# Will this change to a Trainium2 kernel pass its check?

The kernel runs 3 model parts in a row (bertb, ebf, cerebras) on the 8 cores of one Trainium2 chip. It is written with Tile and Bass and kept as a source tree under src/, which a build step joins into one file. The check builds it, runs it in the instruction-level simulator with the race detector on, and compares the outputs with a reference. The source before the change passes.

## The change

~~~diff
--- a/src/common/features.py
+++ b/src/common/features.py
@@ -10,7 +10,7 @@
         done = {(self.filled, tiles): reads, (self.emptied, tiles): [*reads, *(b[:] for b in self.banks)]}
         for end, tile in writes.items():
             done.setdefault((self.emptied, end), []).append(tile)
-        with self.ctx.tc.tile_critical(name="features", sync_engine=nc.scalar.engine, done=done):
+        with self.ctx.tc.tile_critical(name="features", sync_engine=nc.tensor.engine, done=done):
             section = SimpleNamespace(ins=self.ctx.tc.active_crit_inst)
             for m in range(tiles):
                 if m >= ring:
--- a/src/schedule.py
+++ b/src/schedule.py
@@ -52,8 +52,9 @@
     b_proj.run(ctx, "A")
     b_ffn.down(ctx, "B")
     stage(ctx)
+    b_ffn.up(ctx, "A")
     e_norm.gather(ctx, ctx.mem["b.yB"])
-    b_ffn.up(ctx, "A")
+    stage(ctx)
     b_ffn.down(ctx, "A")
     stage(ctx)
 def ebf(ctx):
@@ -66,6 +67,7 @@
     e_norm.all_tokens(ctx)
     e_local.expand(ctx, 1)
     e_local.center(ctx)
+    stage(ctx)
     last = e_local.expand(ctx, 0)
     norms.tables(ctx, last)
     normed = e_local.normalize(ctx)
~~~

## Review

The diff changes the sync_engine of the features section, moves b_ffn.up before e_norm.gather, and adds two stage calls in src/schedule.py. What do stage, ebf and the order around both hunks look like in this file?

~~~text
$ cat -n src/schedule.py | sed -n '1,80p'
1	from contextlib import ExitStack
2	from src.bertb import attention as b_att, ffn as b_ffn, loads as b_loads, output as b_out, plan as b_plan, proj as b_proj, qkv as b_qkv
3	from src.cerebras import attention as c_att, ffn as c_ffn, loads as c_loads, norm as c_norm, pick as c_pick, plan as c_plan, proj as c_proj, qkv as c_qkv
4	from src.common import consts, norms
5	from src.common.arena import Arena
6	from src.common.context import Ctx
7	from src.common.order import stage
8	from src.common.stream import Stream
9	from src.ebf import attention as e_att, consts as e_consts, ffn as e_ffn, loads as e_loads, local as e_local, merge as e_merge, norm as e_norm, plan as e_plan, qkv as e_qkv
10	STAGES = (*b_plan.STAGES, *e_plan.STAGES, *c_plan.STAGES)
11	def buffers():
12	    return [*consts.buffers(STAGES[0], STAGES[-1]), *b_plan.buffers(), *e_plan.buffers(), *c_plan.buffers()]
13	def run(tc, ins, outs):
14	    with ExitStack() as stack:
15	        mem = Arena(tc, stack, buffers(), STAGES)
16	        ctx = Ctx(tc, {k: v[:] for k, v in ins.items()}, [o[:] for o in outs], mem, tc.nc.partition_id())
17	        ctx.stream = Stream(ctx)
18	        ctx.consts = consts.Consts(ctx)
19	        bert(ctx)
20	        ebf(ctx)
21	        cerebras(ctx)
22	def bert(ctx):
23	    b_loads.first(ctx)
24	    b_qkv.prepare(ctx)
25	    b_loads.second(ctx)
26	    e_loads.vectors(ctx)
27	    c_loads.vectors(ctx)
28	    ctx.share["b.cols"].convert(ctx, "act")
29	    norms.tables(ctx)
30	    b_loads.third(ctx)
31	    e_loads.w_in(ctx, 1)
32	    b_qkv.run(ctx)
33	    stage(ctx)
34	    b_att.run(ctx)
35	    stage(ctx)
36	    for part in "BA":
37	        b_proj.send(ctx, part)
38	    stage(ctx)
39	    for name in ("e.cols", "t.cols", "c.cols"):
40	        ctx.share[name].convert(ctx)
41	    e_consts.early(ctx)
42	    e_consts.edges_of_gathered(ctx)
43	    stage(ctx)
44	    landed = b_proj.arrived(ctx, "A")
45	    e_loads.w_in(ctx, 0, landed)
46	    e_loads.projections(ctx, landed)
47	    e_loads.output(ctx, landed)
48	    b_proj.run(ctx, "B")
49	    stage(ctx)
50	    b_ffn.up(ctx, "B")
51	    stage(ctx)
52	    b_proj.run(ctx, "A")
53	    b_ffn.down(ctx, "B")
54	    stage(ctx)
55	    e_norm.gather(ctx, ctx.mem["b.yB"])
56	    b_ffn.up(ctx, "A")
57	    b_ffn.down(ctx, "A")
58	    stage(ctx)
59	def ebf(ctx):
60	    e_norm.own_window(ctx)
61	    landed = e_norm.edges(ctx)
62	    e_qkv.prepare(ctx)
63	    e_loads.bias(ctx, landed)
64	    e_loads.merge(ctx, landed)
65	    e_loads.ffn(ctx, landed)
66	    e_norm.all_tokens(ctx)
67	    e_local.expand(ctx, 1)
68	    e_local.center(ctx)
69	    last = e_local.expand(ctx, 0)
70	    norms.tables(ctx, last)
71	    normed = e_local.normalize(ctx)
72	    e_qkv.run(ctx)
73	    stage(ctx)
74	    e_consts.local_diagonals(ctx, normed)
75	    e_att.run(ctx)
76	    stage(ctx)
77	    e_att.send(ctx)
78	    e_consts.merge_diagonals(ctx)
79	    e_local.convolve(ctx)
80	    e_local.project(ctx)
~~~

Lines 54-58 and 66-69 give the order around both hunks: up A, gather, stage, down A after the change, and a stage between e_local.center and e_local.expand(ctx, 0). Where is stage defined, and where else is it used?

~~~text
$ grep -rnE 'stage|STAGES|tile_critical|active_crit_inst' src
src/ebf/plan.py:4:STAGES = ("e.x", "e.in", "e.qkv", "e.att", "e.conv", "e.mix", "e.merge", "e.up", "e.down")
src/schedule.py:7:from src.common.order import stage
src/schedule.py:10:STAGES = (*b_plan.STAGES, *e_plan.STAGES, *c_plan.STAGES)
src/schedule.py:12:    return [*consts.buffers(STAGES[0], STAGES[-1]), *b_plan.buffers(), *e_plan.buffers(), *c_plan.buffers()]
src/schedule.py:15:        mem = Arena(tc, stack, buffers(), STAGES)
src/schedule.py:33:    stage(ctx)
src/schedule.py:35:    stage(ctx)
src/schedule.py:38:    stage(ctx)
src/schedule.py:43:    stage(ctx)
src/schedule.py:49:    stage(ctx)
src/schedule.py:51:    stage(ctx)
src/schedule.py:54:    stage(ctx)
src/schedule.py:58:    stage(ctx)
src/schedule.py:73:    stage(ctx)
src/schedule.py:76:    stage(ctx)
src/schedule.py:83:    stage(ctx)
src/schedule.py:93:    stage(ctx)
src/common/arena.py:22:def assign(bufs, stages):
src/common/arena.py:23:    at = {s: i for i, s in enumerate(stages)}
src/common/arena.py:50:    def __init__(self, tc, stack, bufs, stages):
src/common/arena.py:51:        self.offsets = assign(bufs, stages)
src/common/stream.py:11:        with tc.tile_critical(name=f"load{self.turn}", done={(sem, 16 * len(pieces)): [tile[:]]}):
src/common/stream.py:12:            section = tc.active_crit_inst
src/common/order.py:7:def stage(ctx):
src/common/attention.py:60:        with self.ctx.tc.tile_critical(name=f"{self.name}_attention", sync_engine=self.nc.vector.engine, done=done):
src/common/features.py:13:        with self.ctx.tc.tile_critical(name="features", sync_engine=nc.scalar.engine, done=done):
src/common/features.py:14:            section = SimpleNamespace(ins=self.ctx.tc.active_crit_inst)
src/common/attention_twice.py:52:        with self.ctx.tc.tile_critical(name="attention_twice", sync_engine=self.nc.vector.engine, done=done):
src/cerebras/plan.py:4:STAGES = ("c.x", "c.qkv", "c.att", "c.proj", "c.norm", "c.up", "c.down", "c.out")
src/bertb/plan.py:4:STAGES = ("b.in", "b.qkv", "b.att", "b.mix", "b.up", "b.down")
~~~

The list shows stage defined at src/common/order.py:7, and the features section at src/common/features.py:13, beside three other tile_critical sections. What does stage order in src/common/order.py?

~~~text
$ cat -n src/common/order.py | sed -n '1,50p'
1	from concourse import mybir
2	def depend(ctx, later, earlier, sync):
3	    kind = mybir.DependencyClass.Sync if sync else mybir.DependencyClass.NoSync
4	    ctx.tc.add_manual_dep(later, earlier.name, mybir.DependencyInfo(kind, mybir.DependencyReason.DATA), reason="order of the queues and links")
5	def follow(ctx, later, earlier, sync=True):
6	    depend(ctx, later.ins, earlier.ins, sync)
7	def stage(ctx):
8	    ctx.tc.no_sync_barrier()
~~~

The grep shows the features section at src/common/features.py:13, where sync_engine moves from nc.scalar.engine to nc.tensor.engine. Which engines run inside this section, and which semaphores do they wait on and increment?

~~~text
$ cat -n src/common/features.py | sed -n '1,60p'
1	from types import SimpleNamespace
2	from src.common.matmul import accumulate
3	from src.common.types import P
4	class Features:
5	    def __init__(self, ctx, name, tiles, width, banks):
6	        self.ctx, self.tiles, self.banks = ctx, tiles, [ctx.mem.bank(b, (P, width)) for b in banks]
7	        self.filled, self.emptied = (ctx.tc.alloc_semaphore(f"{name}_{s}") for s in ("filled", "emptied"))
8	    def run(self, terms, act, reads, writes):
9	        nc, tiles, ring = self.ctx.nc, self.tiles, len(self.banks)
10	        done = {(self.filled, tiles): reads, (self.emptied, tiles): [*reads, *(b[:] for b in self.banks)]}
11	        for end, tile in writes.items():
12	            done.setdefault((self.emptied, end), []).append(tile)
13	        with self.ctx.tc.tile_critical(name="features", sync_engine=nc.scalar.engine, done=done):
14	            section = SimpleNamespace(ins=self.ctx.tc.active_crit_inst)
15	            for m in range(tiles):
16	                if m >= ring:
17	                    nc.tensor.wait_ge(self.emptied, m - ring + 1)
18	                accumulate(nc, self.banks[m % ring][:], terms(m)).then_inc(self.filled, 1)
19	            for m in range(tiles):
20	                nc.scalar.wait_ge(self.filled, m + 1)
21	                act(m, self.banks[m % ring][:]).then_inc(self.emptied, 1)
22	        return section
~~~

stage is tc.no_sync_barrier (order.py:8). In features.py:15-21 the tensor engine fills banks and waits on emptied, and scalar waits on filled and increments emptied. Where are sync_engine, tile_critical and no_sync_barrier in the library?

~~~text
$ grep -rnE 'sync_engine|no_sync_barrier|def tile_critical' lib/concourse
(library or docs, not printed)
~~~

The grep points to lib/concourse/tile_rust.pyi:823-824 for no_sync_barrier and 849-851 for tile_critical. What do the comments there say about the barrier and the entry wait by sync_engine?

~~~text
$ cat -n lib/concourse/tile_rust.pyi | sed -n '812,885p'
(library or docs, not printed)
~~~

The stub comment says that, within one basic block, the barrier orders earlier trace before later trace on all engines and adds no waits; inside a tile_critical body it has no effect, and a strict barrier behind it ends it for any loop, branch or block() that follows that strict barrier. The lines did not show what the entry sync_engine covers. Where do the docs speak of a critical section and its sync_engine?

~~~text
$ grep -rnE 'sync_engine|tile_critical|critical section' docs
(library or docs, not printed)
~~~

The grep points to docs/trainium-docs/programming-models/02-tile.md:118-140 for critical sections, which treat a section with done separately. How do these lines treat a section with done?

~~~text
$ cat -n docs/trainium-docs/programming-models/02-tile.md | sed -n '114,174p'
(library or docs, not printed)
~~~

02-tile.md:118-164 treats sections with done apart from those without. features.py:6 takes banks from ctx.mem.bank, and schedule.py:15 makes mem an Arena. How does Arena place and order shared bytes and banks?

~~~text
$ cat -n src/common/arena.py | sed -n '1,80p'
1	from dataclasses import dataclass
2	from random import Random
3	from src.common.types import BF16, F32, P, size_of
4	SBUF_BYTES = 212_800
5	BANK_BYTES = 2048
6	TRIES = 400
7	BANKS = 8
8	@dataclass(frozen=True)
9	class Buf:
10	    name: str
11	    free: tuple
12	    first: str
13	    last: str
14	    dtype: object = BF16
15	    parts: int = P
16	    @property
17	    def nbytes(self):
18	        n = size_of(self.dtype)
19	        for f in self.free:
20	            n *= f
21	        return -(-n // 32) * 32
22	def assign(bufs, stages):
23	    at = {s: i for i, s in enumerate(stages)}
24	    spans = {b.name: (at[b.first], at[b.last]) for b in bufs}
25	    assert len(spans) == len(bufs) and all(a <= b for a, b in spans.values())
26	    order, dice, worst = sorted(bufs, key=lambda b: (-b.nbytes, b.name)), Random(1), None
27	    for _ in range(TRIES):
28	        offsets, worst = _place(order, spans)
29	        if worst is None:
30	            return offsets
31	        order.remove(worst)
32	        order.insert(dice.randrange(max(1, len(order) // 2)), worst)
33	    raise AssertionError(f"arena: {worst.name} ({worst.nbytes} B) does not fit in {worst.first}..{worst.last}")
34	def _place(order, spans):
35	    placed, offsets = [], {}
36	    for b in order:
37	        first, last = spans[b.name]
38	        spot = 0
39	        for low, high, a, z in sorted(placed):
40	            if a <= last and first <= z:
41	                if spot + b.nbytes <= low:
42	                    break
43	                spot = max(spot, high)
44	        if spot + b.nbytes > SBUF_BYTES:
45	            return None, b
46	        placed.append((spot, spot + b.nbytes, first, last))
47	        offsets[b.name] = spot
48	    return offsets, None
49	class Arena:
50	    def __init__(self, tc, stack, bufs, stages):
51	        self.offsets = assign(bufs, stages)
52	        self.bufs = {b.name: b for b in bufs}
53	        self.sbuf = stack.enter_context(tc.sbuf_pool(name="arena", bufs=1))
54	        self.psum = stack.enter_context(tc.psum_pool(name="banks", bufs=1))
55	        self.tiles, self.count = {}, 0
56	    def __getitem__(self, name):
57	        if name not in self.tiles:
58	            b = self.bufs[name]
59	            self.tiles[name] = self.sbuf.tile([b.parts, *b.free], b.dtype, name=name.replace(".", "_"), offset=self.offsets[name])
60	        return self.tiles[name]
61	    def fresh(self, name):
62	        self.tiles.pop(name, None)
63	        return self[name]
64	    def bank(self, first, shape, dtype=F32):
65	        self.count += 1
66	        return self.psum.tile(list(shape), dtype, name=f"bank{first}_{self.count}", offset=first * BANK_BYTES)
67	class Ring:
68	    def __init__(self, arena, slots):
69	        self.arena, self.slots, self.turn = arena, list(slots), 0
70	    def next(self, *shape, dtype=F32):
71	        slot = self.slots[self.turn % len(self.slots)]
72	        self.turn += 1
73	        return self.arena.fresh(slot) if isinstance(slot, str) else self.arena.bank(slot, shape, dtype)
~~~

Arena.bank takes a tile at first*2048 from one PSUM pool, and SBUF tiles come from another pool (arena.py:53-66); their offsets follow Buf sizes and stages, not the trace. Who builds Features, runs it, and hangs a dependency on its section?

~~~text
$ grep -rnE 'Features\(|features\.|Features|follow\(|depend\(|\.section|issue_after|def tables|sync=False|def (gather|own_window|edges|all_tokens|expand|center|prepare|up|down)\(' src
src/ebf/norm.py:10:def gather(ctx, y):
src/ebf/norm.py:17:def own_window(ctx):
src/ebf/norm.py:21:def edges(ctx):
src/ebf/norm.py:31:def all_tokens(ctx):
src/ebf/consts.py:21:            follow(ctx, made, after)
src/ebf/ffn.py:2:from src.common.features import Features
src/ebf/ffn.py:8:def up(ctx):
src/ebf/ffn.py:13:    return Features(ctx, "e_up", M, OWN, (2, 3, 6, 7)).run(terms, act, [w[:], x[:], cols.cols[:]], {M: out[:]})
src/ebf/ffn.py:14:def down(ctx):
src/ebf/local.py:4:from src.common.features import Features
src/ebf/local.py:10:def expand(ctx, half):
src/ebf/local.py:15:    return Features(ctx, f"e_in{half}", M, WIN, (4, 5, 6)).run(terms, act, [w[:], x[:], cols.cols[:]], {M: out[:]})
src/ebf/local.py:16:def center(ctx):
src/ebf/local.py:35:def edges(ctx, t, start, n, at=None):
src/ebf/qkv.py:8:def prepare(ctx):
src/common/stream.py:14:                depend(self.ctx, section, self.last, sync=False)
src/common/stream.py:16:                depend(self.ctx, section, after.ins, sync=True)
src/common/order.py:2:def depend(ctx, later, earlier, sync):
src/common/order.py:5:def follow(ctx, later, earlier, sync=True):
src/common/order.py:6:    depend(ctx, later.ins, earlier.ins, sync)
src/common/features.py:4:class Features:
src/common/exchange.py:8:            follow(ctx, cc.last_trigger, after)
src/common/norms.py:21:def tables(ctx, after=None):
src/common/norms.py:24:        follow(ctx, load, after, sync=False)
src/common/norms.py:30:def center(ctx, x, small, out):
src/cerebras/norm.py:7:def gather(ctx, y, small, order):
src/cerebras/ffn.py:4:from src.common.features import Features
src/cerebras/ffn.py:9:def up(ctx):
src/cerebras/ffn.py:14:    Features(ctx, "c_up", HM, T, (4, 5, 6, 7)).run(terms, act, [w[:], x[:], cols.cols[:]], {HM: out[:]})
src/cerebras/ffn.py:15:def down(ctx):
src/bertb/ffn.py:3:from src.common.features import Features
src/bertb/ffn.py:9:def up(ctx, part):
src/bertb/ffn.py:15:    Features(ctx, f"b_up{part}", M, n, (2, 3, 6, 7)).run(terms, act, [wup[:], x1T[:], cols.cols[:]], writes)
src/bertb/ffn.py:18:def down(ctx, part):
src/bertb/qkv.py:12:def prepare(ctx):
~~~

local.py:15 returns the section, schedule.py passes it to norms.tables, whose norms.py:24 follows it without sync. The swap changes the order in which gather (norm.py:10) and up(A) are traced. Which tiles, banks and exchange steps do gather, own_window, edges and all_tokens use?

~~~text
$ cat -n src/ebf/norm.py | sed -n '1,60p'
1	import concourse.bass as bass
2	from src.common import exchange, norms
3	from src.common.arena import Ring
4	from src.common.transpose import to_features
5	from src.common.types import ALU
6	from src.common.views import broadcast
7	from src.ebf.config import GROUP, HALO, KT, OWN, Q, T, WIN
8	def true_order(ps):
9	    return ps[:].rearrange("p k (m u) -> p k u m", m=GROUP)
10	def gather(ctx, y):
11	    nc, mem = ctx.nc, ctx.mem
12	    small, xn, xnT, xh = mem["e.small"], mem["e.xn"], mem["e.xnT"], mem["e.xh"]
13	    norms.stats(ctx, y[:], small, "pool")
14	    norms.center(ctx, y[:], small, xn[:])
15	    to_features(ctx, Ring(mem, (4,)), xn[:], xnT[:].rearrange("p k (u m) -> p k u m", m=GROUP), "dve", true_order)
16	    exchange.all_gather(ctx, xh[:, 1:9], xnT[:], "R p k t -> S p R k t")
17	def own_window(ctx):
18	    mem, cols = ctx.mem, ctx.share["e.cols"]
19	    for k in range(KT):
20	        _affine(ctx, mem["e.hg"][:, k, HALO : HALO + OWN], mem["e.xnT"][:, k, :], cols, "g", k)
21	def edges(ctx):
22	    nc, mem, cols = ctx.nc, ctx.mem, ctx.share["e.cols"]
23	    xh, edge = mem["e.xh"], mem["e.edge"]
24	    nc.vector.tensor_copy(out=edge[:, :, :HALO], in_=xh[:, bass.ds(ctx.pid, 1), :, OWN - HALO :][:, 0])
25	    nc.vector.tensor_copy(out=edge[:, :, HALO:], in_=xh[:, bass.ds(ctx.pid + 2, 1), :, :HALO][:, 0])
26	    nc.vector.tensor_tensor(out=edge[:], in0=edge[:], in1=broadcast(cols.block("g_g", KT), 2, 2 * HALO), op=ALU.mult)
27	    for side, start in ((0, 0), (1, WIN - HALO)):
28	        last = nc.vector.tensor_tensor(
29	            out=mem["e.hg"][:, :, start : start + HALO], in0=edge[:, :, side * HALO : (side + 1) * HALO], in1=broadcast(cols.block("b_g", KT), 2, HALO), op=ALU.add)
30	    return last
31	def all_tokens(ctx):
32	    mem, cols = ctx.mem, ctx.share["e.cols"]
33	    xh, parity = mem["e.xh"], ctx.pid % 2
34	    for k in range(KT):
35	        hq = mem["e.hq"][:, k, :].rearrange("p (s t) -> p s t", t=Q)
36	        _affine(ctx, hq[:, :, bass.ds(1 - parity, OWN // 2)], xh[:, 1:9, k, bass.ds(OWN // 2 * parity, OWN // 2)], cols, "a", k)
37	        neighbour = xh[:, bass.ds(2 * parity, 8), k, bass.ds((OWN - 1) * (1 - parity), 1)]
38	        _affine(ctx, hq[:, :, bass.ds((Q - 1) * parity, 1)], neighbour, cols, "a", k)
39	    for k in range(KT):
40	        _affine(ctx, mem["e.ha"][:, k, :].rearrange("p (s t) -> p s t", t=OWN), xh[:, 1:9, k, :], cols, "a", k)
41	def _affine(ctx, out, in_, cols, which, k):
42	    ctx.nc.vector.tensor_scalar(out=out, in0=in_, scalar1=cols.col(f"g_{which}", k), scalar2=cols.col(f"b_{which}", k), op0=ALU.mult, op1=ALU.add)
~~~

norm.py:12-23 shows gather using e.small, e.xn, e.xnT, e.xh and bank 4, and later readers of e.xh. The new stage precedes expand(0); e_qkv.prepare is traced before it. Which spans do these buffers have?

~~~text
$ grep -rnE 'Buf\(|"e\.(in|qkv|att|conv|mix|merge|up|down)"|memset|mem\[f"|mem\.fresh|w, x|def (prepare|buffers)' src/ebf
src/ebf/consts.py:8:    nc.gpsimd.memset(flip[:], 0.0)
src/ebf/consts.py:10:    nc.gpsimd.memset(mask[:], 0.0)
src/ebf/consts.py:11:    nc.gpsimd.memset(mask[:, HALO : HALO + T], 1.0)
src/ebf/consts.py:13:    ctx.nc.gpsimd.memset(ctx.mem["e.xh"][:, 0], 0.0)
src/ebf/consts.py:14:    ctx.nc.gpsimd.memset(ctx.mem["e.xh"][:, 9], 0.0)
src/ebf/plan.py:4:STAGES = ("e.x", "e.in", "e.qkv", "e.att", "e.conv", "e.mix", "e.merge", "e.up", "e.down")
src/ebf/plan.py:5:def buffers():
src/ebf/plan.py:8:        Buf("e.raw", (112,), "b.in", "b.mix"),
src/ebf/plan.py:9:        Buf("e.cols", (112,), "b.in", "e.down", F32),
src/ebf/plan.py:10:        Buf("t.raw", (120,), "b.in", "b.mix"),
src/ebf/plan.py:11:        Buf("t.cols", (120,), "b.in", "e.conv", F32),
src/ebf/plan.py:12:        Buf("e.diag", (TAPS * m, 128), "e.att", "e.conv"),
src/ebf/plan.py:13:        Buf("e.diag3", (MERGE_TAPS * m, 128), "e.conv", "e.merge"),
src/ebf/plan.py:14:        Buf("e.flip", (TILE,), "b.in", "e.att"),
src/ebf/plan.py:15:        Buf("e.mask", (WIN + 8 * OWN,), "b.in", "e.merge"),
src/ebf/plan.py:16:        Buf("e.bias", (HEADS, TILES, T), "e.x", "e.att", parts=TILE),
src/ebf/plan.py:17:        *(Buf(f"e.w{n}", (KT, HEADS * 64), "b.mix", "e.att") for n in "qkv"),
src/ebf/plan.py:18:        Buf("e.rows", (2, D), "b.in", "e.down", parts=1),
src/ebf/plan.py:19:        Buf("e.bv", (HEADS * 64,), "b.in", "e.att"),
src/ebf/plan.py:20:        Buf("e.win1", (KT, GATE), "b.qkv", "e.in"),
src/ebf/plan.py:21:        Buf("e.win0", (KT, GATE), "b.mix", "e.in"),
src/ebf/plan.py:22:        Buf("e.wo", (8, D), "e.x", "e.mix"),
src/ebf/plan.py:23:        Buf("e.wout", (m, D), "b.mix", "e.conv"),
src/ebf/plan.py:24:        Buf("e.wmerge", (m, D), "e.x", "e.merge"),
src/ebf/plan.py:25:        Buf("e.wmup", (KT, MUP), "e.x", "e.up"),
src/ebf/plan.py:26:        Buf("e.wmdown", (MUP // 128, D), "e.x", "e.down"),
src/ebf/plan.py:27:        Buf("e.xn", (D,), "b.down", "e.x", parts=OWN),
src/ebf/plan.py:28:        Buf("e.xnT", (KT, OWN), "b.down", "e.in"),
src/ebf/plan.py:29:        Buf("e.xh", (10, KT, OWN), "b.mix", "e.in"),
src/ebf/plan.py:30:        Buf("e.edge", (KT, 8), "e.x", "e.x"),
src/ebf/plan.py:31:        Buf("e.ha", (KT, T), "e.x", "e.att"),
src/ebf/plan.py:32:        Buf("e.hq", (KT, 8 * Q), "e.x", "e.qkv"),
src/ebf/plan.py:33:        Buf("e.hg", (KT, WIN), "e.x", "e.in"),
src/ebf/plan.py:34:        *(Buf(f"e.both{half}", (m, WIN), "e.in", "e.conv") for half in range(2)),
src/ebf/plan.py:35:        Buf("e.kT", (2, T), "e.qkv", "e.att"),
src/ebf/plan.py:36:        Buf("e.qT", (HEADS, 8 * Q), "e.qkv", "e.att"),
src/ebf/plan.py:37:        Buf("e.v", (T // 128, HEADS, 128), "e.qkv", "e.att"),
src/ebf/plan.py:38:        *(Buf(f"e.p{i}", (T,), "e.att", "e.att", parts=TILE) for i in range(4)),
src/ebf/plan.py:39:        *(Buf(f"e.pT{i}", (T // 128, 8 * Q), "e.att", "e.att") for i in range(2)),
src/ebf/plan.py:40:        Buf("e.peak", (4,), "e.att", "e.att", F32),
(70 lines in all)
~~~

The result shows e.win0, e.xh, e.xnT and e.hg ending at stage e.in, while e.kT, e.qT and e.v begin at e.qkv (plan.py:21-37), so shared bytes are permitted. Those lines did not show the body of prepare or expand, nor exact offsets; 40 of 70 lines were printed. Does the check stop on a cycle of waits at the new stage?

## Verdict

1. The change names tensor as sync_engine in Features, swaps gather and up(A), and adds a stage before down(A) and before e_local.expand(ctx, 0).
2. sync_engine: tensor is in the body (features.py:17-18), and the body waits on filled and emptied itself (features.py:17-21). norms.py:24 follows the section without sync; the effect of that edge with the tensor engine was not read, so it stays open but light.
3. Swap: gather uses e.small, e.xn, e.xnT, e.xh and bank 4 (norm.py:12-16); up(A) uses banks 2, 3, 6, 7 (bertb/ffn.py:15). e.xn and e.xnT start at b.down, e.xh at b.mix (plan.py:27-29). The span of e.small and the tiles of up(A) were not read.
4. New stage in ebf: within its basic block, and with the limits noted above, no_sync_barrier keeps earlier trace ahead of later trace on every engine. e_qkv.prepare (schedule.py:62) lies before it, expand(ctx, 0) after it. Before, the first later stage was schedule.py:73, behind both.
5. e.win0 and e.hg end at e.in; e.kT, e.qT and e.v begin at e.qkv (plan.py:21, 33-37). arena.py:40 lets such spans share bytes. If prepare writes one of these over bytes that expand(ctx, 0) still reads, the write needs that read's release, while the barrier holds the read behind the write: a cycle.
6. The tile of prepare and the offsets are open. This risk weighs most: deadlock.

Forecast: deadlock.

## The check

~~~text
tile_stack_bertb_ebf_cerebras.py: 46 modules, 1746 lines
E   concourse.bass_interp.DeadlockException: Deadlock detected!
E   Tile e_qT_1822 (needed by I-1823, InstMemset from src/ebf/qkv.py:9) is waiting for a slot of tag 'offset=152416 bytes=2368 bufs=1 align_bytes=32' of pool 'arena' (bufs=1); live tiles on the bytes of that tag's free slots: e_win0_1112.
E   Tile e_v_1826 (needed by I-1827, InstMemset from src/ebf/qkv.py:11) is waiting for a slot of tag 'offset=147808 bytes=4608 bufs=1 align_bytes=32' of pool 'arena' (bufs=1); live tiles on the bytes of that tag's free slots: e_hg_1809, e_win0_1112.
E   If tiles on the same bytes must be live at the same time, give one of them other bytes, for example with offset= or a larger ring window.
Core 0 deadlocked waiting for tile slot e_qT_1822 (space=SB, bytes=303104, tag=Some("offset=152416 bytes=2368 bufs=1 align_bytes=32_arena_95")) in I-1823
Core 0 deadlocked waiting for tile slot e_v_1826 (space=SB, bytes=589824, tag=Some("offset=147808 bytes=4608 bufs=1 align_bytes=32_arena_95")) in I-1827
(cores stuck: [0]; every core's waits and its program are in check.log)
1 failed
~~~

## Finding the cause

The check stops: at the build e_qT (qkv.py:9) waits for bytes of the live tile e_win0, and e_v (qkv.py:11) for bytes of e_win0 and e_hg. What does prepare write, on which engine, and what does run need of it?

~~~text
$ cat -n src/ebf/qkv.py | sed -n '1,50p'
1	from src.common import evac
2	from src.common.arena import Ring
3	from src.common.attention import Values
4	from src.common.matmul import accumulate, chunks
5	from src.common.types import P
6	from src.common.views import broadcast
7	from src.ebf.config import HEADS, KT, Q, T
8	def prepare(ctx):
9	    ctx.nc.gpsimd.memset(ctx.mem["e.qT"][:], 0.0)
10	    ctx.nc.gpsimd.memset(ctx.mem["e.kT"][64:, 1, :], 0.0)
11	    ctx.nc.gpsimd.memset(ctx.mem["e.v"][:, :, :, 64:], 1.0)
12	def run(ctx):
13	    nc, mem, cols = ctx.nc, ctx.mem, ctx.share["e.cols"]
14	    acc = Ring(mem, (0, 1, 2, 3))
15	    for name, src, pieces in (("q", mem["e.hq"], ((0, 8 * Q),)), ("k", mem["e.ha"], chunks(T, 384))):
16	        w = mem[f"e.w{name}"]
17	        for start, n in pieces:
18	            for slot, parts in ((0, P), (1, 64)):
19	                ps = acc.next(P, 400)
20	                accumulate(nc, ps[:parts, :n], ((w[:, k, slot * P : slot * P + parts], src[:, k, start : start + n]) for k in range(KT)))
21	                if name == "k":
22	                    evac.add_bias(nc, "act", mem["e.kT"][:parts, slot, start : start + n], ps[:parts, :n], cols.col(f"k{slot}", 0, parts))
23	                    continue
24	                for base in range(0, parts, 64):
25	                    out = mem["e.qT"][base : base + 64, 2 * slot + base // 64, :]
26	                    evac.add_bias(nc, "dve", out, ps[base : base + 64, :n], cols.col(f"q{slot}", 0, 64, base), 0.125)
27	def values(ctx):
28	    mem = ctx.mem
29	    tile = lambda t: [(mem["e.ha"][:, k, t * P : (t + 1) * P], mem["e.wv"][:, k, :]) for k in range(KT)]
30	    v, bias = mem["e.v"], mem["e.bv"][:].rearrange("p (h e) -> p h e", e=64)
31	    pairs = range(0, T // P, 2)
32	    out = [v[:, t : t + 2, :, :64] for t in pairs]
33	    return Values([[tile(t), tile(t + 1)] for t in pairs], out, broadcast(bias, 1, 2), [mem["e.ha"][:], mem["e.wv"][:], mem["e.bv"][:]])
~~~

The message names e_win0 and e_hg as the live tiles, and local.py:15 showed the section of expand reading w and x. Which tiles does expand(ctx, half) take?

~~~text
$ cat -n src/ebf/local.py | sed -n '1,45p'
1	import concourse.bass as bass
2	from src.common import evac
3	from src.common.arena import Ring
4	from src.common.features import Features
5	from src.common.matmul import accumulate
6	from src.common.types import AF, ALU, P
7	from src.common.views import broadcast, tile_of
8	from src.ebf.config import D, GATE, HALO, KT, OWN, PAIR, TAPS, WIN
9	M = GATE // P
10	def expand(ctx, half):
11	    nc, mem, cols = ctx.nc, ctx.mem, ctx.share["e.cols"]
12	    w, x, out, key = mem[f"e.win{half}"], mem["e.hg"], mem[f"e.both{half}"], "b_in_value" if half else "b_in"
13	    terms = lambda m: [(tile_of(w[:, k, :], m, M), x[:, k, :]) for k in range(KT)]
14	    act = lambda m, ps: nc.scalar.activation(out[:, m, :], ps, AF.Gelu_apprx_tanh, bias=cols.col(key, m), scale=1.0)
15	    return Features(ctx, f"e_in{half}", M, WIN, (4, 5, 6)).run(terms, act, [w[:], x[:], cols.cols[:]], {M: out[:]})
16	def center(ctx):
17	    nc, mem = ctx.nc, ctx.mem
18	    val, cen, sq = mem["e.both1"], mem["e.cen"], mem["e.sq"]
19	    ps = mem.bank(7, (P, WIN))
20	    accumulate(nc, ps[:], ((ctx.consts.ones[:], val[:, m, :]) for m in range(M)))
21	    nc.vector.scalar_tensor_tensor(out=cen[:], in0=broadcast(ps[:], 1, M), scalar=-1.0 / GATE, in1=val[:], op0=ALU.mult, op1=ALU.add)
22	    nc.vector.tensor_tensor(out=sq[:], in0=cen[:], in1=cen[:], op=ALU.mult)
23	def normalize(ctx):
24	    nc, mem, cols = ctx.nc, ctx.mem, ctx.share["e.cols"]
25	    cen, sq, rstd, var = mem["e.cen"], mem["e.sq"], mem["e.rstd"], mem["e.var"]
26	    ps = mem.bank(7, (P, WIN))
27	    accumulate(nc, ps[:], ((ctx.consts.ones[:], sq[:, m, :]) for m in range(M)))
28	    nc.scalar.activation(var[:], ps[:], AF.Ln, bias=ctx.consts.eps[:], scale=1.0 / GATE)
29	    nc.scalar.activation(rstd[:], var[:], AF.Exp, scale=-0.5)
30	    nc.vector.tensor_tensor(out=cen[:], in0=cen[:], in1=broadcast(rstd[:], 1, M), op=ALU.mult)
31	    for m in range(M):
32	        nc.vector.tensor_scalar(out=cen[:, m, :], in0=cen[:, m, :], scalar1=cols.col("g_s", m), scalar2=cols.col("b_s", m), op0=ALU.mult, op1=ALU.add)
33	    edges(ctx, cen, 0, HALO)
34	    return edges(ctx, cen, WIN - HALO, HALO)
35	def edges(ctx, t, start, n, at=None):
36	    mask = ctx.mem["e.mask"][:, bass.ds(ctx.pid * OWN + (start if at is None else at), n)]
37	    part = t[:, :, start : start + n]
38	    return ctx.nc.vector.tensor_tensor(out=part, in0=part, in1=broadcast(mask, 1, part.shape[1]), op=ALU.mult)
39	def convolve(ctx):
40	    nc, mem = ctx.nc, ctx.mem
41	    ring, z, diag = Ring(mem, (6, 7)), mem["e.z"], mem["e.diag"]
42	    for m0 in range(0, M, 4):
43	        ps = ring.next(P, 4, PAIR)
44	        for i in range(4):
45	            accumulate(nc, ps[:, i, :], ((diag[:, j * M + m0 + i, :], mem["e.cen"][:, m0 + i, j : j + PAIR]) for j in range(TAPS)))
~~~

The message lists two waiting tiles, e_qT_1822 and e_v_1826. Does check.log name any further instruction or tile that waits at the same stop, and the barrier that holds expand(ctx, 0) back?

~~~text
$ grep -rnE 'waiting|barrier|Barrier|live tiles|blocked|I-18[0-9][0-9]' check.log
3:Core 0, ins I-2020, InstTileBarrier from src/common/order.py:8 deadlocked waiting for instruction I-1823, InstMemset from src/ebf/qkv.py:9 to start in instruction I-2020
4:Core 0, ins I-2020, InstTileBarrier from src/common/order.py:8 deadlocked waiting for instruction I-1827, InstMemset from src/ebf/qkv.py:11 to start in instruction I-2020
5:Core 0, ins I-3881, InstRemoteWaitInc from src/common/features.py:13 deadlocked waiting for instruction I-2020, InstTileBarrier from src/common/order.py:8 to start in instruction I-3881
6:Core 0, ins I-3882, InstRemoteWaitInc from src/common/features.py:13 deadlocked waiting for instruction I-2020, InstTileBarrier from src/common/order.py:8 to start in instruction I-3882
7:Core 0, ins I-3883, InstRemoteWaitInc from src/common/features.py:13 deadlocked waiting for instruction I-2020, InstTileBarrier from src/common/order.py:8 to start in instruction I-3883
8:Core 0, ins I-3884, InstRemoteWaitInc from src/common/features.py:13 deadlocked waiting for instruction I-2020, InstTileBarrier from src/common/order.py:8 to start in instruction I-3884
9:Core 0, ins I-3885, InstRemoteWaitInc from src/common/features.py:13 deadlocked waiting for instruction I-2020, InstTileBarrier from src/common/order.py:8 to start in instruction I-3885
10:Core 0, ins I-3886, InstRemoteWaitInc from src/common/features.py:13 deadlocked waiting for instruction I-2020, InstTileBarrier from src/common/order.py:8 to start in instruction I-3886
11:Core 0, ins I-3887, InstRemoteWaitInc from src/common/features.py:13 deadlocked waiting for instruction I-2020, InstTileBarrier from src/common/order.py:8 to start in instruction I-3887
12:Core 0, ins I-3888, InstNoOp from src/common/features.py:13 deadlocked waiting for instruction I-3886, InstRemoteWaitInc from src/common/features.py:13 to start in instruction I-3888
13:Core 0, ins I-3888, InstNoOp from src/common/features.py:13 deadlocked waiting for instruction I-3883, InstRemoteWaitInc from src/common/features.py:13 to start in instruction I-3888
14:Core 0, ins I-3888, InstNoOp from src/common/features.py:13 deadlocked waiting for instruction I-3887, InstRemoteWaitInc from src/common/features.py:13 to start in instruction I-3888
15:Core 0, ins I-3888, InstNoOp from src/common/features.py:13 deadlocked waiting for instruction I-3884, InstRemoteWaitInc from src/common/features.py:13 to start in instruction I-3888
16:Core 0, ins I-3888, InstNoOp from src/common/features.py:13 deadlocked waiting for instruction I-3881, InstRemoteWaitInc from src/common/features.py:13 to start in instruction I-3888
17:Core 0, ins I-3888, InstNoOp from src/common/features.py:13 deadlocked waiting for instruction I-3885, InstRemoteWaitInc from src/common/features.py:13 to start in instruction I-3888
18:Core 0, ins I-3888, InstNoOp from src/common/features.py:13 deadlocked waiting for instruction I-2020, InstTileBarrier from src/common/order.py:8 to start in instruction I-3888
[cut]
~~~

In check.log lines 3-7, barrier I-2020 waits for the memsets of qkv.py:9 and 11, and features.py:13 instructions wait for I-2020. e_qkv.run, which fills e.qT and e.kT, is traced behind expand(ctx, 0) (schedule.py:69-72). Does tracing e_qkv.prepare after expand(ctx, 0) free the build?

The message names e_qT (offset 152416, qkv.py:9) and e_v (offset 147808, qkv.py:11) waiting for slots on bytes of e_win0, and for e_v also of e_hg. Spans in plan.py:21, 33, 36 and 37 end at e.in and begin at e.qkv, so the arena shares those bytes. expand(ctx, 0) reads e.win0 and e.hg (local.py:12-15). In src/schedule.py e_qkv.prepare is traced ahead of the added stage, expand(ctx, 0) behind it. The barrier I-2020 waits for both memsets to start (check.log:3-4), the memsets wait for the release of the tiles that expand(ctx, 0) reads, and instructions at features.py:13 wait for I-2020 (check.log:5-11). The stage added between center and expand(ctx, 0) closed this cycle; before the change the next stage after prepare lay behind both (schedule.py:73).

~~~diff
--- a/src/schedule.py
+++ b/src/schedule.py
@@ -60,7 +60,6 @@
 def ebf(ctx):
     e_norm.own_window(ctx)
     landed = e_norm.edges(ctx)
-    e_qkv.prepare(ctx)
     e_loads.bias(ctx, landed)
     e_loads.merge(ctx, landed)
     e_loads.ffn(ctx, landed)
@@ -69,6 +68,7 @@
     e_local.center(ctx)
     stage(ctx)
     last = e_local.expand(ctx, 0)
+    e_qkv.prepare(ctx)
     norms.tables(ctx, last)
     normed = e_local.normalize(ctx)
     e_qkv.run(ctx)
~~~

The build likely finds no cycle, because the memsets of e.qT, e.kT and e.v are traced behind the barrier and behind the last reads of e.win0 and e.hg. They still precede e_qkv.run, so the run likely passes with unchanged values.

~~~text
tile_stack_bertb_ebf_cerebras.py: 46 modules, 1746 lines
Relative error of output 0 in the simulator: 2.595e-03
Relative error of output 1 in the simulator: 4.678e-03
Relative error of output 2 in the simulator: 5.329e-03
1 passed
~~~

The fix was run again with one part left out at a time (lines of the changed kernel):
- src/schedule.py:63: needed; without it: E   concourse.bass_interp.DeadlockException: Deadlock detected!
- src/schedule.py:72: needed; without it: E   concourse.bass_interp.WorkerFailure: Worker process crashed during simulation: 1 (exit code 1), 2 (exit code 1), 3 (exit code 1), 4 (exit code 1), 5 (exit code 1), 6 (exit code 1), 7 (exit code 1)

## Why

In src/schedule.py the change put a stage ahead of e_local.expand(ctx, 0) and behind e_qkv.prepare. The memsets of e.qT and e.v (src/ebf/qkv.py:9 and 11) waited for bytes of e.win0, e.v also for those of e.hg, both read by expand(ctx, 0). A barrier of src/common/order.py:8 waited for both memsets to start, and instructions at src/common/features.py:13 for that barrier: a deadlock at the build. With prepare moved behind expand(ctx, 0) the check passed, the rest of the change kept; with the earlier call left in too, it deadlocked again. No run took out that stage alone. In these runs, memsets traced ahead of the reads of the bytes they reuse failed with a stage between the two, and held with no stage between them or with the memsets traced after the reads.

Read before the verdict: src/schedule.py:1-80, src/common/order.py:1-50, src/common/features.py:1-60, lib/concourse/tile_rust.pyi:812-885, docs/trainium-docs/programming-models/02-tile.md:114-174, src/common/arena.py:1-80, src/ebf/norm.py:1-60.
